# Will this change to a Trainium2 kernel pass its check?

The kernel runs 3 model parts in a row (falcon3, mt5d, qwen306) on the 8 cores of one Trainium2 chip. It is written with Tile and Bass and kept as a source tree under src/, which a build step joins into one file. The check builds it, runs it in the instruction-level simulator with the race detector on, and compares the outputs with a reference. The source before the change passes.

## The change

~~~diff
--- a/src/common/arena.py
+++ b/src/common/arena.py
@@ -14,8 +14,10 @@
         self.base = -(-nc._sbuf_addr_for_side(None) // 32) * 32
         self.slab = nc.alloc_sbuf_tensor("slab", [128, self.total], mybir.dt.uint8)
         self.taken, self.constants = [], set()
-        self.bank = [nc.alloc_psum_tensor(f"bank{i}", [128, 512], F32) for i in range(8)]
-        self.tensors = {b.name: b for b in self.bank}
+        psum = [nc.alloc_psum_tensor(f"banks{i}", [128, 1024], F32) for i in range(4)]
+        self.tensors = {t.name: t for t in psum}
+        self.pair = [t[:] for t in psum]
+        self.bank = [t[:, 512 * h:512 * h + 512] for t in psum for h in range(2)]
     def place(self, name, shape, dtype, at, live):
         end = at + row_bytes(shape, dtype)
         assert at % 32 == 0 and end <= self.total, (name, at, end)
--- a/src/common/kernel.py
+++ b/src/common/kernel.py
@@ -17,7 +17,7 @@
         self.pe, self.act, self.dve, self.pool = (Engine(line) for line in (self.P, self.A, self.V, self.G))
         self.sp = nc.sync
         self.arena = Arena(nc)
-        self.bank = self.arena.bank
+        self.bank, self.pair = self.arena.bank, self.arena.pair
         self.w = Stream(self)
         self.batch = [Batch(self, f"c{i}", line) for i, line in enumerate((self.A, self.A, self.G))]
         self.y0_all = nc.dram_tensor("y0_all", [256, 2048], BF16)
--- a/src/mt5d/cross.py
+++ b/src/mt5d/cross.py
@@ -4,7 +4,7 @@
 from src.mt5d import attention, out
 from src.mt5d.config import DIM, GROUPS, HALVES, OWN, SCALE
 PARTS = (((0, 1), 0, 6), ((2, 3), 0, 6), ((4, 5), 0, 6), (tuple(range(6)), 6, 2))
-BANKS = (0, 1, 2, 7)
+BANKS = (0, 2, 4, 7)
 R, MINUS = 12, 14
 def part(i):
     tiles, core, n = PARTS[i]
@@ -50,27 +50,24 @@
     p = k.m
     for head, token, n, row in GROUPS[g]:
         half = slice(64 * head, 64 * head + 64)
-        for bank, lo, hi in ((g, 0, 512), (3 + g, 512, 640)):
-            mm = k.pe.matmul(k.bank[bank][row:row + n, 0:hi - lo], p.qk[half, 0, token:token + n], p.ck[half, lo:hi], start=True, stop=True)
+        for lo, hi in ((0, 512), (512, 640)):
+            mm = k.pe.matmul(k.pair[g][row:row + n, lo:hi], p.qk[half, 0, token:token + n], p.ck[half, lo:hi], start=True, stop=True)
     return k.P.up(mm)
 def reduced(k, g, full):
-    p = k.m
     k.V.wait(full)
-    k.dve.reduce_max(p.small[:, g:g + 1], k.bank[g][:], X)
-    return k.V.up(k.dve.reduce_max(p.small[:, 3 + g:4 + g], k.bank[3 + g][:, 0:128], X))
+    return k.V.up(k.dve.reduce_max(k.m.small[:, g:g + 1], k.pair[g][:, 0:640], X))
 def shifted(k, g, last, factor):
     p = k.m
-    m, m2, r, minus = (p.small[:, i:i + 1] for i in (g, 3 + g, R + g // 2, MINUS + g // 2))
+    m, r, minus = (p.small[:, i:i + 1] for i in (g, R + g // 2, MINUS + g // 2))
     if g != 1:
         k.V.wait(factor)
         last = k.V.up(k.dve.tensor_scalar(minus, r, -1.0, None, ALU.mult))
     k.V.wait(last)
-    return k.V.up(k.dve.scalar_tensor_tensor(m, m, m2, minus, ALU.max, ALU.mult))
+    return k.V.up(k.dve.tensor_tensor(m, m, minus, ALU.mult))
 def exps(k, g, ready):
     p = k.m
     m, scale = (p.small[:, i:i + 1] for i in (g, R + g // 2))
-    softmax.exps(k, p.cp[g][:, 0:512], k.bank[g][:], m, scale, ready)
-    return softmax.exps(k, p.cp[g][:, 512:640], k.bank[3 + g][:, 0:128], m, scale, ready)
+    return softmax.exps(k, p.cp[g][:], k.pair[g][:, 0:640], m, scale, ready)
 def run(k):
     p = k.m
     mix, w = p.mix_all, p.wo
@@ -116,7 +113,7 @@
     ready.append(shifted(k, 2, reduced(k, 2, full[2]), second))
     own(k, kept)
     done = [exps(k, g, ready[g]) for g in range(3)]
-    turn = lambda g: attention.turned(k, p.cp[g], p.cpT[g], [(g, 0, k.V, k.dve.tensor_copy)] + [(3 + g, 2, k.A, k.act.copy)] * (g == 2), done[g])
+    turn = lambda g: attention.turned(k, p.cp[g], p.cpT[g], [(2 * g, 0, k.V, k.dve.tensor_copy)] + [(2 * g + 1, 2, k.A, k.act.copy)] * (g == 2), done[g])
     weigh = lambda g: attention.weighed(k, g, p.cv, p.cpT[g], 640, turns[g])
     turns = [turn(0), turn(1)]
     k.P.wait(*p.cv_in)
--- a/src/qwen306/ffn.py
+++ b/src/qwen306/ffn.py
@@ -5,7 +5,7 @@
     b = k.bank[bank]
     k.P.wait(after, *loaded)
     k.A.wait(columns(k, b, w, src, 8, depth, 16))
-    k.A.up(k.act.copy(out[:], b[:, 0:128]))
+    return k.A.up(k.act.copy(out[:], b[:, 0:128]))
 def send(k, dst, src):
     k.x.gather(dst[:], src[:], "R p f -> S p R f")
 def total(k, parts_in, bank, out, x):
--- a/src/schedule.py
+++ b/src/schedule.py
@@ -183,6 +183,7 @@
     sum2_in = k.x.to_first(p.sum2[:], lambda r: p.sum2[:, r, :], p.part[1][:])
     with Section(k):
         m_reduce.run(k, (1, 4))
+        warm(k, 7, 5)
     y1_in = m_reduce.send(k)
     k.x.first_has(y0_in, sum2_in, y1_in)
     k.is_first = k.sp_rank == 0
~~~

## Review

The change pairs the PSUM banks and moves the cross-attention scores. Which banks do the first steps in src/mt5d/cross.py write, and what does each engine wait for before them?

~~~text
$ cat -n src/mt5d/cross.py | sed -n '1,80p'
1	from src.common import norms, softmax
2	from src.common.kernel import ACT, ALU, X, ds
3	from src.common.warm import warm
4	from src.mt5d import attention, out
5	from src.mt5d.config import DIM, GROUPS, HALVES, OWN, SCALE
6	PARTS = (((0, 1), 0, 6), ((2, 3), 0, 6), ((4, 5), 0, 6), (tuple(range(6)), 6, 2))
7	BANKS = (0, 1, 2, 7)
8	R, MINUS = 12, 14
9	def part(i):
10	    tiles, core, n = PARTS[i]
11	    return slice(tiles[0], tiles[-1] + 1), slice(24 * core, 24 * core + 24 * n)
12	def residual(k):
13	    for (tiles, core, n), bank in zip(PARTS, BANKS):
14	        for i in tiles:
15	            at = 24 * n * (i - tiles[0])
16	            mm = k.pe.matmul(k.bank[bank][:, at:at + 24 * n].rearrange("p (r n) -> p r n", r=n), k.c.ident[:],
17	                             k.m.h_all[:, core:core + n, 24 * i:24 * i + 24], start=i == tiles[0], stop=False, skip_group_check=True)
18	    k.P.up(mm)
19	def product_of(k, i):
20	    tiles, _, n = PARTS[i]
21	    return k.bank[BANKS[i]][:, 0:24 * n * len(tiles)].rearrange("p (i n) -> p i n", n=24 * n)
22	def stream(k, i, full):
23	    k.A.wait(full)
24	    return k.A.up(k.act.copy(k.m.xh[(slice(None), *part(i))], product_of(k, i)))
25	def keep(k, i, after):
26	    k.V.wait(after)
27	    return k.V.up(k.dve.tensor_copy(k.m.xs[(slice(None), *part(i))], product_of(k, i)))
28	def squares(k, i, h_in):
29	    at = (slice(None), *part(i))
30	    k.A.wait(h_in)
31	    return k.A.up(k.act.activation(k.m.xsq[at], k.m.xh[at], ACT.Square))
32	def own(k, after):
33	    k.G.wait(*after)
34	    k.m.x_in = k.G.up(k.pool.tensor_copy(k.m.x[:], k.m.xs[:, :, ds(k.rank * OWN, OWN)]))
35	def q(k, t, bank, tiles):
36	    p = k.m
37	    lo, n = HALVES[t]
38	    for j in tiles:
39	        mm = k.pe.matmul(bank[:, 0:n], p.wcq[:, j, :], p.xh[:, j, lo:lo + n], start=j == 0, stop=j == 5)
40	    return mm
41	def sums(k, t, bank, after):
42	    p = k.m
43	    lo, n = HALVES[t]
44	    k.P.wait(*after)
45	    for row in range(0, 128, n):
46	        for j in range(6):
47	            mm = k.pe.matmul(bank[row:row + n, 0:1], p.xsq[:, j, lo:lo + n], k.c.ones[:, 0:1], start=j == 0, stop=j == 5)
48	    return k.P.up(mm)
49	def scores(k, g):
50	    p = k.m
51	    for head, token, n, row in GROUPS[g]:
52	        half = slice(64 * head, 64 * head + 64)
53	        for bank, lo, hi in ((g, 0, 512), (3 + g, 512, 640)):
54	            mm = k.pe.matmul(k.bank[bank][row:row + n, 0:hi - lo], p.qk[half, 0, token:token + n], p.ck[half, lo:hi], start=True, stop=True)
55	    return k.P.up(mm)
56	def reduced(k, g, full):
57	    p = k.m
58	    k.V.wait(full)
59	    k.dve.reduce_max(p.small[:, g:g + 1], k.bank[g][:], X)
60	    return k.V.up(k.dve.reduce_max(p.small[:, 3 + g:4 + g], k.bank[3 + g][:, 0:128], X))
61	def shifted(k, g, last, factor):
62	    p = k.m
63	    m, m2, r, minus = (p.small[:, i:i + 1] for i in (g, 3 + g, R + g // 2, MINUS + g // 2))
64	    if g != 1:
65	        k.V.wait(factor)
66	        last = k.V.up(k.dve.tensor_scalar(minus, r, -1.0, None, ALU.mult))
67	    k.V.wait(last)
68	    return k.V.up(k.dve.scalar_tensor_tensor(m, m, m2, minus, ALU.max, ALU.mult))
69	def exps(k, g, ready):
70	    p = k.m
71	    m, scale = (p.small[:, i:i + 1] for i in (g, R + g // 2))
72	    softmax.exps(k, p.cp[g][:, 0:512], k.bank[g][:], m, scale, ready)
73	    return softmax.exps(k, p.cp[g][:, 512:640], k.bank[3 + g][:, 0:128], m, scale, ready)
74	def run(k):
75	    p = k.m
76	    mix, w = p.mix_all, p.wo
77	    product = lambda i, tiles, n: out.product(k, out.side_by_side(k.bank[BANKS[i]], n, PARTS[i][0][0]), w, mix, tiles, 24 * PARTS[i][1], n, first=False)
78	    k.P.wait(*p.w_in["wo"], *p.w_in["wcq"])
79	    full = [k.P.up(product(u, PARTS[u][0], 144)) for u in range(3)]
80	    p.mix_arrived = full[0]
~~~

cross.py shows that BANKS hold the products (0, 1, 2, 7 before; 0, 2, 4, 7 after) and that scores used banks g and 3+g, while pair g is now banks 2g and 2g+1. Which banks do run's sums and q steps use, and what is ordered before scores in the remainder of run?

~~~text
$ cat -n src/mt5d/cross.py | sed -n '80,140p'
80	    p.mix_arrived = full[0]
81	    h_in, kept, sq = [], [], []
82	    for u in range(3):
83	        h_in.append(stream(k, u, full[u]))
84	        kept.append(keep(k, u, h_in[u]))
85	        if u < 2:
86	            sq.append(squares(k, u, h_in[u]))
87	    k.P.wait(h_in[1])
88	    q(k, 0, k.bank[6], range(4))
89	    product(3, (0, 1, 2), 48)
90	    k.P.wait(h_in[2])
91	    q_in = k.P.up(q(k, 0, k.bank[6], (4, 5)))
92	    full = k.P.up(product(3, (3, 4, 5), 48))
93	    sq.append(squares(k, 2, h_in[2]))
94	    k.A.wait(q_in)
95	    q_in = k.A.up(k.act.activation(p.qk[:, 0, 0:128], k.bank[6][:, 0:128], ACT.Copy, scale=SCALE))
96	    full = sums(k, 0, k.bank[5], sq), full
97	    h_in.append(stream(k, 3, full[1]))
98	    factor = norms.rsqrt(k, p.small[:, R:R + 1], k.bank[5][:, 0:1], DIM, full[0])
99	    late = squares(k, 3, h_in[3])
100	    kept.append(keep(k, 3, h_in[3]))
101	    k.P.wait(q_in, *kept[:2])
102	    full = [scores(k, 0), scores(k, 1)]
103	    warm(k, 6, 2)
104	    k.P.wait(kept[3])
105	    q_in = k.P.up(q(k, 1, k.bank[7], range(6)))
106	    last = [reduced(k, 0, full[0])]
107	    k.V.wait(q_in)
108	    q_in = k.V.up(k.dve.tensor_scalar(p.qk[:, 0, 128:192], k.bank[7][:, 0:64], SCALE, None, ALU.mult))
109	    ready = [shifted(k, 0, last[0], factor)]
110	    read, second = norms.power(k, p.small[:, R + 1:R + 2], k.bank[5][:, 0:1], DIM, sums(k, 1, k.bank[5], [late, factor]))
111	    warm(k, 6, 1)
112	    k.P.wait(q_in, read, kept[2])
113	    full.append(scores(k, 2))
114	    warm(k, 6, 2)
115	    ready.append(shifted(k, 1, reduced(k, 1, full[1]), factor))
116	    ready.append(shifted(k, 2, reduced(k, 2, full[2]), second))
117	    own(k, kept)
118	    done = [exps(k, g, ready[g]) for g in range(3)]
119	    turn = lambda g: attention.turned(k, p.cp[g], p.cpT[g], [(g, 0, k.V, k.dve.tensor_copy)] + [(3 + g, 2, k.A, k.act.copy)] * (g == 2), done[g])
120	    weigh = lambda g: attention.weighed(k, g, p.cv, p.cpT[g], 640, turns[g])
121	    turns = [turn(0), turn(1)]
122	    k.P.wait(*p.cv_in)
123	    weighs = [weigh(0)]
124	    turns.append(turn(2))
125	    weighs += [weigh(1), weigh(2)]
126	    for t in range(2):
127	        attention.divided(k, t, *weighs[t + 1])
~~~

Those lines show q on banks 6 and 7, sums on bank 5, and scores of group 2 waiting for read and kept[2], which matters since pair 2 is banks 4 and 5. Line 119 hands turned its banks (2g, and 2g+1 for group 2, after the change), while those of weighed and divided are not named there; all three functions lie in src/mt5d/attention.py. Which banks do these functions write and read, and which waits stand before each of them?

~~~text
$ cat -n src/mt5d/attention.py | sed -n '1,80p'
1	from src.common import softmax
2	from src.common.arena import BF16
3	from src.common.kernel import ACT, ALU, X
4	from src.common.warm import warm
5	from src.mt5d import qkv
6	from src.mt5d.config import GROUPS, HALVES, KEYS, SCALE
7	HALF_BANKS = ((3, 7), (4, 6))
8	def masked(k):
9	    c = k.c
10	    for g in range(2):
11	        k.pe.matmul(k.bank[3 + g][:, 0:128], c.ident[:], c.causal[:], start=True, stop=True)
12	    for rows in (slice(64), slice(64, 128)):
13	        k.pe.matmul(k.bank[5][rows, 128:192], c.ident[rows, rows], c.causal[rows, rows], start=True, stop=True)
14	def scores(k, g):
15	    p, n = k.m, KEYS[g]
16	    b = k.bank[3 + g]
17	    k.P.wait(p.qk_in)
18	    for head, token, rows, row in GROUPS[g]:
19	        half = slice(64 * head, 64 * head + 64)
20	        mm = k.pe.matmul(b[row:row + rows, 0:n], p.qk[half, 0, token:token + rows], p.qk[half, 1, 0:n], start=False, stop=True, skip_group_check=True)
21	    return k.P.up(mm)
22	def exps(k, g, full):
23	    p = k.m
24	    rows = k.bank[3 + g][:, 0:KEYS[g]]
25	    m = p.small[:, g:g + 1]
26	    k.V.wait(full)
27	    ready = softmax.shift(k, m, SCALE, k.V.up(k.dve.reduce_max(m, rows, X)))
28	    return softmax.exps(k, p.p[g][:], rows, m, SCALE, ready)
29	def turned(k, p, pT, banks, rows):
30	    keys, tiles, marks = p.shape[1], pT.shape[1], []
31	    k.P.wait(rows)
32	    for i, (bank, lo, line, copy) in enumerate(banks):
33	        hi = banks[i + 1][1] if i + 1 < len(banks) else tiles
34	        n = min(128, keys - 128 * lo)
35	        b = k.bank[bank].bitcast(BF16)
36	        for t in range(lo, hi):
37	            full = k.pe.transpose(b[0:n, 128 * (t - lo):128 * (t - lo) + 128], p[:, 128 * t:128 * t + n], k.c.ident[:])
38	        line.wait(k.P.up(full))
39	        marks.append(line.up(copy(pT[0:n, lo:hi, :], b[0:n, 0:128 * (hi - lo)].rearrange("p (t n) -> p t n", n=128))))
40	    return marks
41	def weighed(k, g, v, pT, keys, turns):
42	    c, tiles, marks = k.c, range(-(-keys // 128)), []
43	    k.P.wait(*turns)
44	    for bank, lhsT in zip(HALF_BANKS[g // 2], (lambda at, t, head: c.ones[at, 0:64], lambda at, t, head: v[at, t, 64 * head:64 * head + 64])):
45	        for head, token, n, row in GROUPS[g]:
46	            for t in tiles:
47	                at = slice(0, min(128, keys - 128 * t))
48	                mm = k.pe.matmul(k.bank[bank][64 * head:64 * head + 64, token:token + n], lhsT(at, t, head), pT[at, t, row:row + n],
49	                                 start=t == 0, stop=t == tiles[-1], skip_group_check=True)
50	        marks.append(k.P.up(mm))
51	    return marks
52	def run(k):
53	    p = k.m
54	    qkv.run(k)
55	    masked(k)
56	    full = [scores(k, g) for g in range(3)]
57	    done = [exps(k, g, full[g]) for g in range(3)]
58	    qkv.turn_v(k)
59	    warm(k, 2, 2)
60	    turns = [turned(k, p.p[g], p.pT[g], [(g, 0, k.V, k.dve.tensor_copy)] + [(3 + g, 1, k.A, k.act.copy)] * (g == 2), done[g]) for g in range(3)]
61	    k.P.wait(p.v_in)
62	    marks = [weighed(k, g, p.v, p.pT[g], KEYS[g], turns[g]) for g in range(3)]
63	    for t in range(2):
64	        divided(k, t, *marks[t + 1])
65	def divided(k, t, sums, full):
66	    p = k.m
67	    lo, n = HALVES[t]
68	    total, mix = (k.bank[i][:, lo:lo + n] for i in HALF_BANKS[t])
69	    inv = p.inv[:, lo:lo + n]
70	    k.A.wait(sums)
71	    k.A.wait(k.A.up(k.act.activation(inv, total, ACT.Ln)))
72	    k.V.wait(k.A.up(k.act.activation(inv, inv, ACT.Exp, scale=-1.0)), full)
73	    p.mix_in = k.V.up(k.dve.tensor_tensor(p.mix[:, lo:lo + n], mix, inv, ALU.mult))
74	def send(k):
75	    return k.x.gather(k.m.mix_all[:], k.m.mix[:], "R p f -> S p R f", late=True)
~~~

attention.py shows HALF_BANKS (3, 7) and (4, 6): bank 4 is both the total of half 1, named at line 68 and read at line 71, and the new home of residual and product 2. Opened hazards are that overlap, a warm landing in an accumulating bank, and weigh(0) over bank 3. When does src/schedule.py call residual and every step around it?

~~~text
$ cat -n src/schedule.py | sed -n '26,100p'
26	        load.qkv(k)
27	        k.sp_rank = k.sp.partition_id()
28	        k.head = k.sp_rank % m_config.ACTIVE
29	        load.wo(k)
30	        load.gate_up(k, 0, "gate")
31	        k.c.make_rest(k)
32	        front.run(k)
33	    attention.send(k, 0)
34	    with Section(k):
35	        attention.second(k)
36	    attention.send(k, 1)
37	    with Section(k):
38	        k.c.turn_cols(k, k.bank[6])
39	        front.own_x(k)
40	        warm(k, 4, 11)
41	    for t in range(2):
42	        with Section(k):
43	            if t == 0:
44	                k.w.hold_sent(p.mix[1])
45	                load.gate_up(k, 0, "up", 0, 1)
46	            wo.run(k, t)
47	        wo.send(k, t)
48	    with Section(k):
49	        wo.squares(k)
50	        wo.residual(k)
51	        warm(k, 4, 14)
52	    wo.send_squares(k)
53	    wo.send_residual(k)
54	    with Section(k):
55	        k.w.hold_sent(p.x1g[1])
56	        k.w.depth = 4
57	        load.gate_up(k, 0, "up", 1, 2)
58	        load.gate_up(k, 1)
59	        ffn.start(k)
60	        for group in (2, 3):
61	            load.gate_up(k, group)
62	        load.down(k, 0, 4)
63	        k.w.depth = 6
64	        ffn.finish(k, lambda: tables(k, SILU))
65	        down.first(k)
66	        down.product(k, (4, 5))
67	        m_load.heads(k, lambda i: load.down(k, 1, 4, (i,)))
68	        k.w.hold(p.bank_free[0], p.bank_free[1])
69	        m_load.memory(k)
70	    down.send(k)
71	def mt5d(k):
72	    p = k.m
73	    with Section(k):
74	        qkv.gained(k, ("wq", "wk", "wv"), "mt5d_g_a")
75	        down.others(k, 6)
76	        down.product(k, (6,))
77	    with Section(k):
78	        tables(k, LN_EXP)
79	        p.norm.square(p.y0[:], reduce.add_up(k, 4))
80	        down.product(k, (8,), by_dve=True)
81	    qkv.send(k, p.y0)
82	    with Section(k):
83	        k.w.hold(p.norm.factors(k.bank[5]))
84	        m_load.cross_attention(k)
85	        m_load.paired(k, "gate", "w_gate")
86	        down.product(k, (7,))
87	    qkv.send_factors(k)
88	    with Section(k):
89	        memory.turn(k, range(5), (4, 5, 6, 7, 4))
90	    with Section(k):
91	        m_attention.run(k)
92	        k.w.hold(p.mix_in)
93	        k.w.depth = 1
94	        q_load.keys(k, 0, 2)
95	    mix = m_attention.send(k)
96	    with Section(k):
97	        qkv.gained(k, ("wcq",), "mt5d_g_c")
98	        cross.residual(k)
99	        memory.keys(k, (4, 5))
100	        memory.take_values(k, 6, 0, 4, memory.values(k, 6, 0, 4), k.A, k.act.copy)
~~~

The first part of src/schedule.py covers the loads and the first steps. Which sections precede and follow cross.run in the second part, and which banks do their arguments name?

~~~text
$ cat -n src/schedule.py | sed -n '100,179p'
100	        memory.take_values(k, 6, 0, 4, memory.values(k, 6, 0, 4), k.A, k.act.copy)
101	        memory.take_values(k, 3, 4, 5, memory.values(k, 3, 4, 5), k.V, k.dve.tensor_copy)
102	        reduce.copy(k)
103	        q_attention.zeros(k)
104	        q_qkv.gains(k)
105	    k.x.arrive(mix, block=True)
106	    down.send_rest(k, 0, 144)
107	    with Section(k):
108	        cross.run(k)
109	        k.w.hold(p.mix_arrived)
110	        k.w.depth = 6
111	        m_load.head_rows(k, "co")
112	        q_load.keys(k, 2, 4)
113	        m_load.paired(k, "up", "w_up")
114	        load.down(k, 2, 4)
115	        q_load.keys(k, 4, 8)
116	        k.w.hold(*out.parts(k, "wco", (0, 1, 2, 5)))
117	        k.w.depth = 1
118	        q_load.values(k, 0, 1)
119	    out.send(k)
120	    with Section(k):
121	        k.turner.run(k, 6, (4, 6, 7))
122	        down.product(k, (9, 10, 11))
123	    with Section(k):
124	        out.take(k, 5, p.x[:])
125	        p.norm.begin(p.x[:], "mt5d_g_m", p.x_in, p.h)
126	        down.product(k, (12,), by_dve=True)
127	    qkv.send(k, p.h)
128	    with Section(k):
129	        k.w.hold(p.norm.factors(k.bank[6]))
130	        k.w.depth = 6
131	        m_load.plain(k, "down", "w_down")
132	        q_load.front(k, "q")
133	        q_load.front(k, "kv")
134	        tables(k, GELU)
135	        down.product(k, (13, 14))
136	    qkv.send_factors(k)
137	    with Section(k):
138	        k.turner.run(k, 7, (4, 5, 7))
139	    with Section(k):
140	        tiles = []
141	        k.w.hold(m_ffn.run(k, lambda: tiles.append(down.fill(k, 15))))
142	        down.move(k, 15, k.bank[3], tiles[0])
143	        k.w.depth = 1
144	        q_load.values(k, 1, 3)
145	    m_ffn.send_next(k)
146	    out.send(k)
147	def qwen306(k):
148	    p = k.q
149	    with Section(k):
150	        tables(k, LN_EXP)
151	        k.turner.run(k, 3, (0, 1, 2))
152	    down.send_rest(k, 144, 368)
153	    with Section(k):
154	        q_qkv.take_x(k, 4)
155	        k.w.hold(p.x_arrived)
156	        k.w.depth = 6
157	        q_load.values(k, 3, 8)
158	        q_load.rest(k)
159	        warm(k, 7, 4)
160	        q_qkv.run(k, 4, 5, 6, 3)
161	        warm(k, 7, 5)
162	        q_attention.scores(k, 4, 5, 6)
163	        warm(k, 7, 7)
164	        q_attention.turned(k, 4, 5, 6)
165	        q_attention.mixed(k, 4)
166	        q_ffn.parts(k, p.wo, p.mix, 2, 2, p.part[0], p.mix_in, p.w_in["wo"])
167	    q_ffn.send(k, p.sum1, p.part[0])
168	    with Section(k):
169	        k.w.hold_sent(p.part[0])
170	        q_load.plain(k, "down", "w_down")
171	        reduce.rows(k, (5, 6), reduce.take(k, 1, reduce.sums(k, 1)))
172	    y0_in = reduce.send(k)
173	    with Section(k):
174	        p.x_in = q_ffn.total(k, p.sum1, 5, p.x, p.x0)
175	        p.norm.begin(p.x[:], "qwen306_g_m", p.x_in, p.h)
176	        warm(k, 7, 3)
177	        factor = p.norm.factors(k.bank[6])
178	        tables(k, SILU)
179	    with Section(k):
~~~

schedule.py shows cross.residual at line 98, then memory.keys(k, (4, 5)) at line 99 in the same section, and cross.run only at line 108. Bank 4 may be overwritten between start and finish of product 2. Which region of banks 4 and 5 does keys write, with which start flag, after which waits?

~~~text
$ cat -n src/mt5d/memory.py | sed -n '1,60p'
1	from src.common.arena import BF16
2	def turn(k, tiles, banks):
3	    p, c, free = k.m, k.c, {}
4	    k.P.wait(*p.w_in["mem"])
5	    for t, bank in zip(tiles, banks):
6	        b = k.bank[bank].bitcast(BF16)
7	        k.P.wait(free.get(bank))
8	        for j in range(6):
9	            full = k.pe.transpose(b[:, 128 * j:128 * j + 128], p.mem[:, t, j::6], c.ident[:])
10	        line, copy = (k.A, k.act.copy) if t % 2 else (k.V, k.dve.tensor_copy)
11	        line.wait(k.P.up(full))
12	        free[bank] = line.up(copy(p.memT[:, :, 128 * t:128 * t + 128], b[:, 0:768].rearrange("p (j n) -> p j n", j=6)))
13	        p.memT_in.append(free[bank])
14	def keys(k, banks):
15	    p = k.m
16	    k.P.wait(*p.memT_in, *p.w_in["wck"])
17	    for bank, lo, hi, line, copy in ((banks[0], 0, 512, k.V, k.dve.tensor_copy), (banks[1], 512, 640, k.A, k.act.copy)):
18	        b = k.bank[bank]
19	        for j in range(6):
20	            mm = k.pe.matmul(b[:, 0:hi - lo], p.wck[:, j, :], p.memT[:, j, lo:hi], start=j == 0, stop=j == 5)
21	        line.wait(k.P.up(mm))
22	        line.up(copy(p.ck[:, lo:hi], b[:, 0:hi - lo]))
23	def values(k, bank, lo, hi, at=0):
24	    p, b = k.m, k.bank[bank]
25	    k.P.wait(*p.memT_in, *p.w_in["wcv"])
26	    for t in range(lo, hi):
27	        c = at + 128 * (t - lo)
28	        for j in range(6):
29	            mm = k.pe.matmul(b[:, c:c + 128], p.memT[:, j, 128 * t:128 * t + 128], p.wcv[:, j, :], start=t == lo and j == 0, stop=j == 5,
30	                             skip_group_check=True)
31	    return k.P.up(mm)
32	def take_values(k, bank, lo, hi, full, line, copy):
33	    p = k.m
34	    line.wait(full)
35	    p.cv_in.append(line.up(copy(p.cv[:, lo:hi, :], k.bank[bank][:, 0:128 * (hi - lo)].rearrange("p (t n) -> p t n", n=128))))
~~~

The read of schedule.py alone leaves open whether product 2 continues the sums that residual opened. Which start and stop flags does out.product set with first=False, and which columns of its bank does it add to?

~~~text
$ cat -n src/mt5d/out.py | sed -n '1,60p'
1	from src.common.kernel import ACT, ALU
2	from src.common.products import added
3	from src.common.tokens import pairs
4	def product(k, out, w, mix, tiles, lo, n, first=True):
5	    for i in tiles:
6	        for c in range(6):
7	            mm = k.pe.matmul(out(i), w[:, c, pairs(i)], mix[:, c, lo:lo + n], start=first and i == tiles[0] and c == 0, stop=c == 5,
8	                             skip_group_check=True)
9	    return mm
10	def side_by_side(bank, n, first=0):
11	    return lambda i: bank[:, n * (i - first):n * (i - first) + n]
12	def parts(k, name, banks):
13	    p, last = k.m, {}
14	    w, flag = getattr(p, name), k.c.core[:, 0:1]
15	    k.P.wait(p.mix_in, *p.w_in[name])
16	    for tiles, bank, line in zip(((0, 1), (2, 3), (4,), (5,)), banks, (k.V, k.A, k.V, k.A)):
17	        for i in tiles:
18	            mm = k.pe.matmul(k.bank[bank][:, 192 * (i % 2):192 * (i % 2) + 192], w[:, pairs(i)], p.mix[:], start=i == tiles[0], stop=True,
19	                             skip_group_check=True)
20	        line.wait(k.P.up(mm))
21	        for i in tiles:
22	            out, src = p.part[:, :, i, :], k.bank[bank][:, 192 * (i % 2):192 * (i % 2) + 192].rearrange("p (s n) -> p s n", s=8)
23	            if line is k.V:
24	                last[line] = k.V.up(k.dve.tensor_scalar(out, src, flag, None, ALU.mult))
25	            else:
26	                last[line] = k.A.up(k.act.activation(out, src, ACT.Copy, scale=flag))
27	    return last.values()
28	def send(k):
29	    k.x.scatter(k.m.part_in[:], k.m.part[:].rearrange("p s i n -> p s (i n)"), "R p S f -> S p R f")
30	def take(k, bank, x):
31	    p = k.m
32	    k.V.wait(added(k, k.bank[bank][:, 0:144], lambda s: p.part_in[:, s, :]))
33	    p.x_in = k.V.up(k.dve.tensor_tensor(p.x[:], k.bank[bank][:, 0:144].rearrange("p (i n) -> p i n", i=6), x, ALU.add))
~~~

keys opens bank 4 columns 0 to 512 with start at j == 0, and product 2 with first=False only adds: the residual of tiles 4 and 5 for cores 0 to 5 is lost. It stays open whether the V copy of bank 4 is ordered before product 2. From where does kernel.py take wait and up?

~~~text
$ cat -n src/common/kernel.py | sed -n '1,60p'
1	import concourse.bass as bass
2	from concourse import mybir
3	from src.common.arena import BF16, Arena
4	from src.common.lines import Engine, Line
5	from src.common.stream import Batch, Stream
6	ACT = mybir.ActivationFunctionType
7	ALU = mybir.AluOpType
8	X = mybir.AxisListType.X
9	ds = bass.ds
10	class Kernel:
11	    def __init__(self, tc, ins, outs):
12	        self.tc, self.nc, self.ins, self.outs = tc, tc.nc, ins, outs
13	        self.counters, self.section = [], None
14	        nc = tc.nc
15	        self.P, self.A, self.V, self.G, self.S = (Line(self, e, n) for e, n in (
16	            (nc.tensor, "pe"), (nc.scalar, "act"), (nc.vector, "dve"), (nc.gpsimd, "pool"), (nc.sync, "sp")))
17	        self.pe, self.act, self.dve, self.pool = (Engine(line) for line in (self.P, self.A, self.V, self.G))
18	        self.sp = nc.sync
19	        self.arena = Arena(nc)
20	        self.bank = self.arena.bank
21	        self.w = Stream(self)
22	        self.batch = [Batch(self, f"c{i}", line) for i, line in enumerate((self.A, self.A, self.G))]
23	        self.y0_all = nc.dram_tensor("y0_all", [256, 2048], BF16)
24	        self.y1_all = nc.dram_tensor("y1_all", [192, 768], BF16)
~~~

kernel.py takes Line and Engine from src/common/lines.py. Does entering or leaving a Section place a barrier between engines, or does it wait for counters, so that the V copy from bank 4 is over before the next section's PE work?

~~~text
$ cat -n src/common/lines.py | sed -n '1,80p'
1	class Counter:
2	    def __init__(self, k, name):
3	        self.k, self.sem, self.n, self.base, self.clocks = k, k.tc.alloc_semaphore(name), 0, 0, {}
4	        k.counters.append(self)
5	    def up(self, ins, by=1, line=None):
6	        ins.then_inc(self.sem, by)
7	        self.n += by
8	        self.clocks[self.n] = dict(line.seen)
9	        return self, self.n
10	def implies(mark, other):
11	    (who, n), (c, m) = mark, other
12	    return n >= m if who is c else who.clocks[n].get(c, 0) >= m
13	class Line(Counter):
14	    def __init__(self, k, eng, name):
15	        super().__init__(k, name)
16	        self.eng, self.seen, self.name, self.open = eng, {}, name, set()
17	    def up(self, ins):
18	        mark = super().up(ins, 1, self)
19	        for touched in self.open:
20	            self.k.section.touch(mark, *touched)
21	        self.open = set()
22	        return mark
23	    def wait(self, *marks):
24	        for m in marks:
25	            if m is None:
26	                continue
27	            who, n = m
28	            if n > who.base and n > self.seen.get(who, 0):
29	                self.eng.wait_ge(who.sem, n - who.base)
30	                for c, v in (*who.clocks[n].items(), (who, n)):
31	                    self.seen[c] = max(v, self.seen.get(c, 0))
32	class Engine:
33	    def __init__(self, line):
34	        self.line = line
35	    def __getattr__(self, name):
36	        method, line = getattr(self.line.eng, name), self.line
37	        def call(*args, **kw):
38	            named = (("out" if i == 0 else "", a) for i, a in enumerate(args))
39	            for key, a in (*named, *kw.items()):
40	                if hasattr(a, "tensor"):
41	                    line.open.add((a.tensor.name, key in ("out", "accum_out")))
42	            return method(*args, **kw)
43	        return call
44	class Section:
45	    def __init__(self, k):
46	        self.k, self.done, self.last = k, {}, {}
47	    def __enter__(self):
48	        for c in self.k.counters:
49	            c.base = c.n
50	        self.body = self.k.tc.tile_critical(done=self.done)
51	        self.body.__enter__()
52	        self.k.section = self
53	        return self
54	    def touch(self, mark, name, writes):
55	        who, n = mark
56	        self.last.setdefault((name, writes), {})[who] = n
57	    def marks(self, name):
58	        found = dict(self.last.get((name, True), {}))
59	        if not (found and name in self.k.arena.constants):
60	            for who, n in self.last.get((name, False), {}).items():
61	                found[who] = max(n, found.get(who, 0))
62	        found = list(found.items())
63	        return [m for m in found if not any(implies(o, m) for o in found if o is not m)]
64	    def __exit__(self, *exc):
65	        if exc[0] is None:
66	            for c in self.k.counters:
67	                if c.n > c.base:
68	                    self.done[c.sem, c.n - c.base] = []
69	                assert not getattr(c, "open", None), f"{c.name}: no mark behind the uses of {c.open}"
70	            for name in dict.fromkeys(name for name, _ in self.last):
71	                for who, n in self.marks(name):
72	                    self.done.setdefault((who.sem, n - who.base), []).append(self.k.arena.tensors[name][:])
73	        self.k.section = None
74	        return self.body.__exit__(*exc)
~~~

lines.py shows that Section hands tile_critical a done table with an entry for each counter that rose in the section and marks for each touched tensor, but not what the next section waits for. The manual pages may say how entry to a critical block is ordered. Which pages in docs describe tile_critical and its done table?

~~~text
$ grep -rnE 'tile_critical|skip_group_check|start=|accumulat' docs
(library or docs, not printed)
~~~

The pages point to section text in 02-tile.md from line 118. How does that page order entry to a critical section against the marks of the section before?

~~~text
$ cat -n docs/trainium-docs/programming-models/02-tile.md | sed -n '114,180p'
(library or docs, not printed)
~~~

Section ordering holds: 02-tile.md has Tile hold later code that depends on how a body with done= used a listed tensor until the listed value is reached, and the kernel has to list true values. lines.py lists the touched tensors at their marks, so the V copy of bank 4 is over before product 2. Bank 5 of pair 2 is guarded before scores(k, 2) by the mark read of norms.power. Which engine's read of the sums does that mark in src/common/norms.py follow, and does rsqrt's read have its own mark factor?

~~~text
$ cat -n src/common/norms.py | sed -n '1,40p'
1	from src.common.consts import EPS
2	from src.common.kernel import ACT, ALU
3	def rsqrt(k, out, total, dim, after):
4	    k.A.wait(after)
5	    k.A.wait(k.A.up(k.act.activation(out, total, ACT.Ln, bias=k.c.eps[0:out.shape[0], :], scale=1.0 / dim)))
6	    return k.A.up(k.act.activation(out, out, ACT.Exp, scale=-0.5))
7	def power(k, out, total, dim, after):
8	    k.V.wait(after)
9	    read = k.V.up(k.dve.tensor_scalar(out, total, 1.0 / dim, EPS, ALU.mult, ALU.add))
10	    k.G.wait(read)
11	    return read, k.G.up(k.pool.tensor_tensor(out, out, k.c.power[0:out.shape[0], :], ALU.pow))
12	def across(k, out, col, diag, bank, t, after):
13	    c = k.c
14	    k.V.wait(after)
15	    d = k.V.up(k.dve.tensor_scalar(diag[:, t, :], c.ident_f[:], col, None, ALU.mult))
16	    k.P.wait(d)
17	    mm = k.P.up(k.pe.matmul(bank[:, 0:128], c.ones_f[:], diag[:, t, :], start=True, stop=True))
18	    k.A.wait(mm)
19	    return k.A.up(k.act.copy(out, bank[:, 0:128]))
20	class Columns:
21	    def __init__(self, k, tiles, tokens, dim, sq, factor):
22	        self.k, self.tiles, self.tokens, self.dim = k, tiles, tokens, dim
23	        self.sq, self.factor, self.read = sq, factor, None
24	    def begin(self, x, gain, after, out):
25	        k = self.k
26	        r = self.tiles // 2
27	        k.V.wait(after)
28	        wide = k.c.col(gain).unsqueeze(3).to_broadcast([128, r, 2, self.tokens])
29	        split = "p (r m) n -> p r m n"
30	        self.ready = k.V.up(k.dve.tensor_tensor(out[:].rearrange(split, m=2), x.rearrange(split, m=2), wide, ALU.mult))
31	        self.square(x, after)
32	    def square(self, x, after):
33	        k = self.k
34	        k.A.wait(after, self.read)
35	        self.squares = k.A.up(k.act.activation(self.sq[:], x, ACT.Square))
36	    def sums(self, bank, column=None):
37	        k, n = self.k, self.tokens
38	        k.P.wait(self.squares)
39	        for i in range(self.tiles):
40	            mm = k.pe.matmul(bank[:, 0:n], k.c.ones[:], self.sq[:, i, :], start=i == 0, stop=i == self.tiles - 1)
~~~

norms.py shows that power's mark read follows V's read of bank 5, and rsqrt is ordered by factor. That DVE and ACT may read across two banks stays unproven. Does the run bear out the lost residual of tiles 4 and 5?

## Verdict

1. The change pairs PSUM banks and moves BANKS in cross.py from (0, 1, 2, 7) to (0, 2, 4, 7). Tiles 4 and 5 for cores 0 to 5 now accumulate in bank 4.
2. schedule.py line 98 runs cross.residual, which puts h_all of those tiles in bank 4 with stop=False. Line 99 runs memory.keys(k, (4, 5)). Its matmul (memory.py line 20) writes bank 4 columns 0 to 512 with start at j == 0. Product 2 follows in cross.run with first=False and adds to what is there. Before the change, bank 2 held these tiles; lines 99 to 101 name banks 3 to 6.
3. No race arises there: both writes are on PE, and Tile orders keys' V copy (memory.py line 22) before the next section's product through the done table.
4. Scores: pairs 0 and 1 follow kept[:2]; pair 2 (banks 4, 5) follows read and kept[2]. weigh(0) writes bank 3 after turn(1) waited for done[1]; weigh(2) writes bank 4 after turns[2]. These are closed.
5. warm(k, 7, 5) follows m_reduce on banks 1 and 4, and sections order its bank.
6. Open: a DVE or ACT read across two banks; likely legal.
7. Heaviest risk: step 2. xh and xs of tiles 4 and 5 for cores 0 to 5 hold product plus the finite key projection in place of product plus residual.

Forecast: wrong values.

## The check

~~~text
tile_stack_falcon3_mt5d_qwen306.py: 41 modules, 1899 lines
Relative error of output 0 in the simulator: 4.505e-03
Relative error of output 1 in the simulator: 6.432e-01
Relative error of output 2 in the simulator: 5.252e-01
E   AssertionError: relative error 6.432111e-01 > 2e-2 in output 1
E   assert 0.6432110624777448 < 0.02
1 failed
~~~

## Finding the cause

Output 1 misses by 6.432e-01, output 2, likely downstream, by 5.252e-01, output 0 passes, and the wide reads raised nothing. Bank 1 is named by none of residual, keys or values in the section of lines 96 to 104. Does moving keys there bring all three outputs back under 2e-2?

The check names output 1 with relative error 6.432111e-01 and raises no race or read error. BANKS in src/mt5d/cross.py became (0, 2, 4, 7), so residual at line 98 of src/schedule.py leaves the open sums of tiles 4 and 5 in bank 4. Line 99, memory.keys(k, (4, 5)), then runs on the same PE queue, writes columns 0 to 512 of bank 4 with start at j == 0 and discards them. In cross.run, product 2 with first=False adds the attention product to the key projection. xh and xs of tiles 4 and 5 for cores 0 to 5 are wrong from there on. Before the change those tiles lay in bank 2, which lines 99 to 101 do not name. Bank 1, left by BANKS, is free in that section.

~~~diff
--- a/src/schedule.py
+++ b/src/schedule.py
@@ -96,7 +96,7 @@
     with Section(k):
         qkv.gained(k, ("wcq",), "mt5d_g_c")
         cross.residual(k)
-        memory.keys(k, (4, 5))
+        memory.keys(k, (1, 5))
         memory.take_values(k, 6, 0, 4, memory.values(k, 6, 0, 4), k.A, k.act.copy)
         memory.take_values(k, 3, 4, 5, memory.values(k, 3, 4, 5), k.V, k.dve.tensor_copy)
         reduce.copy(k)
~~~

The kernel should pass. Outputs 1 and 2 should return to relative errors under 2e-2 and output 0 should stay at 4.505e-03. Bank 1 is next written by scores(k, 0) in cross.run, a later section, which Tile orders behind the V copy of keys.

~~~text
tile_stack_falcon3_mt5d_qwen306.py: 41 modules, 1899 lines
Relative error of output 0 in the simulator: 4.505e-03
Relative error of output 1 in the simulator: 7.315e-03
Relative error of output 2 in the simulator: 7.254e-03
1 passed
~~~

## Why

In src/mt5d/cross.py the change set BANKS to (0, 2, 4, 7), so residual, called at line 98 of src/schedule.py, left the open sums of tiles 4 and 5 for cores 0 to 5 in bank 4. Line 99, memory.keys(k, (4, 5)), then wrote columns 0 to 512 of bank 4 with start at j == 0, and product 2 in cross.run, with first=False, added to the key projection instead of the residual. Output 1 missed by 6.432e-01. With keys on banks 1 and 5 as the one edit, it came to 7.315e-03 and the check passed. In these runs, output 1 failed when keys started a new product in a bank between residual and the product that continued it, and held when the banks of keys were apart from those in BANKS.

Read before the verdict: src/mt5d/cross.py:1-80, src/mt5d/cross.py:80-140, src/mt5d/attention.py:1-80, src/schedule.py:26-100, src/schedule.py:100-179, src/mt5d/memory.py:1-60, src/mt5d/out.py:1-60, src/common/kernel.py:1-60, src/common/lines.py:1-80, docs/trainium-docs/programming-models/02-tile.md:114-180, src/common/norms.py:1-40.
